# Will this change to a Trainium2 kernel pass its check?

The kernel runs 3 model parts in a row (pythia1b, helium, granmoe) on the 8 cores of one Trainium2 chip. It is written with Tile and Bass and kept as a source tree under src/, which a build step joins into one file. The check builds it, runs it in the instruction-level simulator with the race detector on, and compares the outputs with a reference. The source before the change passes.

## The change

~~~diff
--- a/src/helium/gate.py
+++ b/src/helium/gate.py
@@ -19,6 +19,7 @@
             if i == 0:
                 wait(nc.tensor, bank.free)
             inst = step(k, f, bank.f, i)
+    between[K - LAST](k.pe.up(inst))
     wait(nc.tensor, *gains[K - LAST:], k.mark["weights", K - LAST])
     marks = []
     for f, bank in enumerate(banks):
--- a/src/helium/plan.py
+++ b/src/helium/plan.py
@@ -16,7 +16,7 @@
         self.seen = a("small", 9472, "h_seen", [1, 16], BF, (10, 10))
         self.h = [a("part", 3072 * j, f"h{j}", [P, 8, ROWS], BF, (8, 8)) for j in range(2)]
         self.hid = [a("hid", 384 * f, f"h_hid{f}", [P, ROWS], BF, (8, 9)) for f in range(len(FF))]
-        self.part = [a("part", 6144 + 3072 * j, f"h_part{j}", [P, 8, ROWS], BF, (9, 10)) for j in range(2)]
+        self.part = [a("part", 3072 * j, f"h_part{j}", [P, 8, ROWS], BF, (9, 10)) for j in range(2)]
         self.recv = [a("late", 3072 * j, f"h_recv{j}", [P, 8, ROWS], BF, (9, 11)) for j in range(2)]
         self.own = [a("small", 7680 + 384 * j, f"h_own{j}", [P, ROWS], BF, (10, 11)) for j in range(2)]
         self.first_rows = [a(*at, f"h_first_rows{t}", [96, 8, P], BF, (10, 11)) for t, at in enumerate((("mlp", 38912), ("small", 384)))]
--- a/src/pythia1b/plan.py
+++ b/src/pythia1b/plan.py
@@ -42,7 +42,7 @@
         self.pt = [a("att", 3840, "pt_early", [P, 2, HALF], BF, (4, 4)), a("att", 13056, "pt_late", [P, 3, HALF], BF, (4, 4))]
         self.mix = [a("att", 1536, "mix_early", [P, 2, HALF], BF, (4, 10)), a("att", 4608, "mix_late", [P, 2, HALF], BF, (4, 5))]
         self.hid = [[a("hid", 3072 * (1 - h) + 384 * f, f"hid{h}{f}", [P, HALF], BF, (4, 5) if h else (6, 10)) for f in range(FF_TILES)] for h in range(2)]
-        self.part = [[a("part", 3072 * j, f"part{h}{j}", [P, 8, HALF], BF, (5, 6) if h else (9, 11)) for j in range(2)] for h in range(2)]
+        self.part = [[a("part", at + 3072 * j, f"part{h}{j}", [P, 8, HALF], BF, life) for j in range(2)] for h, (at, life) in enumerate(((6144, (8.5, 11)), (0, (5, 6))))]
         self.recv = [None, [a("late", 3072 * j, f"recv1{j}", [P, 8, HALF], BF, (0, 6)) for j in range(2)]]
         self.recv[0] = [a(*at, f"recv0{j}", [P, 8, HALF], BF, life) for j, (at, life) in enumerate(((("att", 2304), (7, 11)), (("mlp", 24576), (10, 11))))]
         self.y = [a("late", 6144 + 3072 * j, f"y{j}", [P, 8, HALF], BF, (0, 10)) for j in range(2)]
--- a/src/schedule.py
+++ b/src/schedule.py
@@ -105,19 +105,22 @@
         wait(nc.scalar, done)
         total = helium_norm.squares(k, s)
         roots = []
-        made = gate.products(k, s, gains, {
-            6: lambda _: rows.turn(k, s, p.own[LATE], (0, 1), p.rows[LATE], p.rows[LATE][:, :, 0]),
-            10: lambda _: roots.append(helium_norm.root(k, s, total)),
-        })
+        between = {i: (lambda _, j=j: early_tile(k, s, j)) for j, i in enumerate((6, 7, 8, 11, 12))}
+        between[9] = lambda _: roots.append(helium_norm.root(k, s, total))
+        between[10] = lambda _: rows.turn(k, s, p.own[LATE], (0, 1), p.rows[LATE], p.rows[LATE][:, :, 0])
+        made = gate.products(k, s, gains, between)
         gate.finish(k, s, made, roots[0])
     rows.send(k, p.late_rows, p.rows[LATE])
     with Section(k) as s:
-        down.tiles(k, s, EARLY, EVEN)
+        down.tiles(k, s, EARLY, EVEN[5:])
         helium_down.tiles(k, s, range(8))
     k.x.scatter_parts(k.he.recv[0][:], k.he.part[0][:])
     with Section(k) as s:
         helium_down.tiles(k, s, range(8, 16))
         output.zeros(k, s)
+def early_tile(k, s, j):
+    wait(k.nc.tensor, k.mark["hid", EARLY, 7])
+    down.tiles(k, s, EARLY, EVEN[j:j + 1], k.nc.scalar)
 def odd_weights(k, s, here, up_done):
     wait(k.nc.sync, here)
     marks = k.stream.run(s, helium_load.gate_up(k, 1))
~~~

## Review

The change moves five early down tiles into gate.products and shifts the offsets of the part tiles. This look is to find what stands around the changed section of src/schedule.py and after it.

~~~text
$ cat -n src/schedule.py | sed -n '81,160p'
81	        down.tiles(k, s, LATE, ODD[4:])
82	    k.x.scatter_parts(p.recv[LATE][1][:], p.part[LATE][1][:])
83	def late_exchange(k):
84	    p = k.py
85	    with Section(k) as s:
86	        up.tiles(k, s, EARLY, (0,))
87	        wait(k.nc.vector, k.mark["hid", EARLY, 0])
88	        fold.tile_on_dve(k, s, LATE, 0)
89	        up.tiles(k, s, EARLY, (1, 2))
90	        wait(k.nc.sync, (k.pe, k.pe.n))
91	        k.stream.run(s, granmoe_load.cache(k, "v")[2:])
92	        up.tiles(k, s, EARLY, (3, 4, 5, 6))
93	        fold.tile(k, s, LATE, 1)
94	    for j in range(2):
95	        k.x.gather_tiles(p.y[j][:], p.own[LATE][j][:])
96	def helium(k):
97	    nc, p = k.nc, k.py
98	    with Section(k) as s:
99	        bank, done = up.product(k, s, EARLY, 7)
100	        gains = helium_norm.gains(k, s, 0)
101	        up.finish(k, s, EARLY, 7, bank, done)
102	        odd_weights(k, s, gains[0], done)
103	        gains += helium_norm.gains(k, s, 1)
104	        nc.scalar.preload_act_table(ACT.Sqrt)
105	        wait(nc.scalar, done)
106	        total = helium_norm.squares(k, s)
107	        roots = []
108	        made = gate.products(k, s, gains, {
109	            6: lambda _: rows.turn(k, s, p.own[LATE], (0, 1), p.rows[LATE], p.rows[LATE][:, :, 0]),
110	            10: lambda _: roots.append(helium_norm.root(k, s, total)),
111	        })
112	        gate.finish(k, s, made, roots[0])
113	    rows.send(k, p.late_rows, p.rows[LATE])
114	    with Section(k) as s:
115	        down.tiles(k, s, EARLY, EVEN)
116	        helium_down.tiles(k, s, range(8))
117	    k.x.scatter_parts(k.he.recv[0][:], k.he.part[0][:])
118	    with Section(k) as s:
119	        helium_down.tiles(k, s, range(8, 16))
120	        output.zeros(k, s)
121	def odd_weights(k, s, here, up_done):
122	    wait(k.nc.sync, here)
123	    marks = k.stream.run(s, helium_load.gate_up(k, 1))
124	    for half in range(2):
125	        k.mark["weights", 8 + 4 * half] = marks[2 * half:2 * half + 2]
126	    for engine in (k.nc.sync, k.nc.gpsimd):
127	        wait(engine, up_done)
128	    k.stream.run(s, helium_load.down(k) + granmoe_load.output(k))
129	    wait(k.nc.sync, keys.pad(k, s))
130	    k.stream.run(s, granmoe_load.cache(k, "k") + granmoe_load.projections(k))
131	def granmoe(k):
132	    p, he = k.py, k.he
133	    with Section(k) as s:
134	        down.tiles(k, s, EARLY, ODD[:1])
135	        warm.fill(k, s, 10)
136	        helium_fold.tile(k, s, 0)
137	    k.x.send(k.gr.y1[:], he.own[0][:, LAST], repeat="R p t -> S p R t")
138	    k.x.scatter_parts(he.recv[1][:], he.part[1][:])
139	    k.x.scatter_parts(p.recv[EARLY][0][:], p.part[EARLY][0][:])
140	    with Section(k) as s:
141	        k.nc.scalar.preload_act_table(ACT.Sqrt)
142	        down.tiles(k, s, EARLY, ODD[1:2])
143	        rows.turn_one(k, s, he.own[0], he.first_rows)
144	        down.tiles(k, s, EARLY, ODD[2:6])
145	        h, squared = granmoe_norm.rows(k, s)
146	        root = granmoe_norm.root(k, s, squared)
147	        there = granmoe_project.emit(k, s, h, root)
148	    rows.send_one(k, he.first_rows)
149	    with Section(k) as s:
150	        down.tiles(k, s, EARLY, ODD[6:7])
151	        new, _ = granmoe_project.turn(k, s, there)
152	        down.tiles(k, s, EARLY, ODD[7:])
153	        folded = helium_fold.tile_on_dve(k, s, 1)
154	        helium_fold.arrived(k, s)
155	    k.x.scatter_parts(p.recv[EARLY][1][:], p.part[EARLY][1][:])
156	    with Section(k) as s:
157	        turned = keys.pairs(k, s, range(6))
158	        rows.turn(k, s, he.own, (1,), he.rows, he.rows[:, :, 0], folded)
159	        early = fold.tile(k, s, EARLY, 0)
160	        wait(k.nc.sync, turned[5])
~~~

Lines 81 to 160 showed helium at 96 to 120: the gate products, then the rows.send at 113, then the early down section. Next: how does gate.products use the between callbacks, the banks and the marks?

~~~text
$ cat -n src/helium/gate.py | sed -n '1,70p'
1	from src.common.names import ACT, ALU, P
2	from src.common.order import wait
3	from src.helium.config import FF, K, ROWS
4	LAST = 4
5	def step(k, f, out, i):
6	    nc, p, n = k.nc, k.he, FF[f]
7	    j, r = divmod(i, 8)
8	    for h, w in enumerate((p.w_gate, p.w_up)):
9	        inst = nc.tensor.matmul(out[0:n, ROWS * h:ROWS * (h + 1)], lhsT=w[j][:, r, P * f:P * f + n], rhs=p.h[j][:, r, :], start=i + h == 0, stop=i == K - 1, skip_group_check=True)
10	    return inst
11	def products(k, s, gains, between):
12	    nc, p = k.nc, k.he
13	    banks = k.banks.hold(s, len(FF))
14	    for i in range(K - LAST):
15	        if i in between:
16	            between[i](k.pe.up(inst))
17	        wait(nc.tensor, gains[i], k.mark.get(("weights", i)))
18	        for f, bank in enumerate(banks):
19	            if i == 0:
20	                wait(nc.tensor, bank.free)
21	            inst = step(k, f, bank.f, i)
22	    wait(nc.tensor, *gains[K - LAST:], k.mark["weights", K - LAST])
23	    marks = []
24	    for f, bank in enumerate(banks):
25	        for i in range(K - LAST, K):
26	            inst = step(k, f, bank.f, i)
27	        marks.append(k.pe.up(inst))
28	    s.frees(marks[-1], *p.w_gate, *p.w_up, *p.h)
29	    k.banks.release(banks)
30	    return list(zip(banks, marks))
31	def scale(k, f, bank, done, root):
32	    nc, p, n = k.nc, k.he, FF[f]
33	    g, u = p.g[f % 2], p.u[f % 2]
34	    wait(nc.vector, done, root, k.mark.get(("g", f % 2)))
35	    m = k.dve.up(nc.vector.tensor_tensor(out=g[0:n], in0=bank.f[0:n, 0:ROWS], in1=p.root[0:n], op=ALU.mult))
36	    wait(nc.scalar, m)
37	    b = k.act.up(nc.scalar.activation(out=g[0:n], in_=g[0:n], func=ACT.Silu))
38	    bank.free = k.dve.up(nc.vector.tensor_tensor(out=u[0:n], in0=bank.f[0:n, ROWS:2 * ROWS], in1=p.root[0:n], op=ALU.mult))
39	    return b, bank.free
40	def multiply(k, s, f, *marks):
41	    nc, p, n = k.nc, k.he, FF[f]
42	    g, u = p.g[f % 2], p.u[f % 2]
43	    wait(nc.vector, *marks)
44	    there = k.dve.up(nc.vector.tensor_tensor(out=p.hid[f][0:n], in0=g[0:n], in1=u[0:n], op=ALU.mult))
45	    k.mark["g", f % 2] = there
46	    s.frees(there, p.hid[f], g, u, p.root)
47	def finish(k, s, made, root):
48	    before = None
49	    for f, (bank, done) in enumerate(made):
50	        marks = scale(k, f, bank, done, root)
51	        if before:
52	            multiply(k, s, *before)
53	        before = (f, *marks)
54	    multiply(k, s, *before)
~~~

The lines so far show that gate.products receives the between callbacks. This look asks how down.tiles takes its engine argument, which banks it opens, and what it frees.

~~~text
$ cat -n src/pythia1b/down.py | sed -n '1,60p'
1	from src.common import evacuate, matmul
2	from src.common.names import P
3	from src.pythia1b.config import FF_TILES, HALF, HEAD_TILES
4	def tile(k, s, half, d, engine):
5	    nc, p = k.nc, k.py
6	    bank = k.banks.next(s)
7	    cols = slice(d * P, (d + 1) * P)
8	    pairs = [(p.w_o[:, m, cols], p.mix[half][:, m, :]) for m in range(HEAD_TILES)]
9	    pairs += [(p.w_down[f // 2][:, f % 2, cols], p.hid[half][f][:]) for f in range(FF_TILES)]
10	    done = matmul.group(k, bank, bank.f[:, 0:HALF], pairs)
11	    there = evacuate.copy(k, engine or (nc.scalar if d // 2 % 2 else nc.vector), bank, done, p.part[half][d % 2][:, d // 2, :], bank.f[:, 0:HALF])
12	    s.frees(there, p.part[half][d % 2])
13	    k.mark["down"] = there
14	    return done
15	def tiles(k, s, half, which, engine=None):
16	    p = k.py
17	    for d in which:
18	        done = tile(k, s, half, d, engine)
19	    s.frees(done, p.w_o, *p.w_down, p.mix[half], *p.hid[half])
20	    return done
~~~

src/helium/gate.py lines 13 to 30 showed that products holds len(FF) banks until line 29; src/pythia1b/down.py line 6 takes banks.next and line 12 frees part. Next: which banks remain for next while the gate products hold theirs?

~~~text
$ cat -n src/common/banks.py | sed -n '1,40p'
1	from src.common.names import BF, F32, P
2	class Bank:
3	    def __init__(self, nc, i):
4	        self.tensor = nc.alloc_psum_tensor(f"bank{i}", [P, 512], F32)
5	        self.f = self.tensor[:]
6	        self.b = self.tensor[:].bitcast(BF)
7	        self.free = None
8	class Banks:
9	    def __init__(self, nc):
10	        self.ring = [Bank(nc, i) for i in range(8)]
11	        self.turn = 0
12	    def next(self, section):
13	        bank = self.ring[self.turn % len(self.ring)]
14	        self.turn += 1
15	        section.banks[bank.tensor.name] = bank
16	        return bank
17	    def hold(self, section, n):
18	        held = [self.next(section) for _ in range(n)]
19	        self.ring, self.turn = [bank for bank in self.ring if bank not in held], 0
20	        return held
21	    def release(self, held):
22	        self.ring, self.turn = self.ring + held, 0
~~~

src/common/banks.py showed that hold removes its banks from the ring and restarts turn, so next serves the rest. Next: do src/helium/config.py's FF and K fix how many banks remain and whether index 12 is K minus LAST?

~~~text
$ cat -n src/helium/config.py | sed -n '1,20p'
1	ROWS, K = 192, 16
2	FF = [128] * 6 + [112]
3	UNITS = sum(FF)
4	EPS = 1e-6
5	LAST = slice(168, 192)
~~~

src/helium/config.py has seven FF entries and K of 16, so hold leaves 1 bank of the 8 in the ring and index 12 is K minus LAST. Next: what do up, wait, Section.frees and the section's end do?

~~~text
$ cat -n src/common/order.py | sed -n '1,70p'
1	class Count:
2	    def __init__(self, tc, name):
3	        self.name, self.sem = name, tc.alloc_semaphore(name)
4	        self.n = 0
5	        self.entry = 0
6	        self.seen = {}
7	    def up(self, inst, after=None, by=1):
8	        if after is not None and after[1] > after[0].entry:
9	            inst.wait_op(after[0].sem, after[1] - after[0].entry, "sem-ge")
10	        inst.then_inc(self.sem, by)
11	        self.n += by
12	        return self, self.n
13	def flat(marks):
14	    for mark in marks:
15	        if isinstance(mark, list):
16	            yield from flat(mark)
17	        elif mark is not None:
18	            yield mark
19	def wait(engine, *marks):
20	    for mark in flat(marks):
21	        count, value = mark
22	        if value > count.entry and value > count.seen.get(engine, 0):
23	            engine.wait_ge(count.sem, value - count.entry)
24	            count.seen[engine] = value
25	class Section:
26	    def __init__(self, k):
27	        self.k, self.done, self.last, self.constants = k, {}, {}, {}
28	    def __enter__(self):
29	        for count in self.k.counts:
30	            count.entry = count.n
31	            count.seen = {}
32	        self.guard = self.k.tc.tile_critical(done=self.done)
33	        self.guard.__enter__()
34	        self.banks = {}
35	        self.k.section = self
36	        return self
37	    def frees(self, mark, *tensors):
38	        count, value = mark
39	        assert value > count.entry, "a mark from before this section"
40	        for t in tensors:
41	            before = self.last.get((t.name, count.name))
42	            self.last[t.name, count.name] = (count, max(value, before[1] if before else 0), t)
43	    def __exit__(self, *exc):
44	        if exc[0] is None:
45	            for bank in self.banks.values():
46	                for mark in flat([bank.free]):
47	                    if mark[1] > mark[0].entry:
48	                        self.frees(mark, bank.tensor)
49	            for count, value, t in self.last.values():
50	                self.done.setdefault((count.sem, value - count.entry), []).append(t[:])
51	            for count in self.k.counts:
52	                if count.n > count.entry:
53	                    self.done.setdefault((count.sem, count.n - count.entry), [])
54	            if self.done:
55	                self.done[next(iter(self.done))].extend(t[:] for t in self.constants.values())
56	            self.k.section = None
57	        return self.guard.__exit__(*exc)
~~~

src/common/order.py showed that wait skips marks at or below the section's entry and values already seen by that engine; frees keeps the highest value per tensor and count. Next: what does copy in the common folder wait for and set?

~~~text
$ grep -rnE '.*' src/common/evacuate.py
1:from src.common.names import ALU
2:from src.common.order import wait
3:def copy(k, engine, bank, ready, out, in_):
4:    wait(engine, ready)
5:    if engine is k.nc.scalar:
6:        bank.free = k.act.up(engine.copy(out=out, in_=in_))
7:    else:
8:        bank.free = k.dve.up(engine.tensor_copy(out=out, in_=in_))
9:    return bank.free
10:def add_tensor(k, bank, ready, out, in_, other, column=None):
11:    nc = k.nc
12:    wait(nc.vector, ready)
13:    if column is None:
14:        inst = nc.vector.tensor_tensor(out=out, in0=in_, in1=other, op=ALU.add)
15:    else:
16:        inst = nc.vector.scalar_tensor_tensor(out=out, in0=in_, scalar=column, in1=other, op0=ALU.add, op1=ALU.add)
17:    bank.free = k.dve.up(inst)
18:    return bank.free
~~~

src/common/order.py lines 19 to 24 showed how marks become waits. The neighbouring question is what matmul.group waits for before its first matmul and which mark it returns.

~~~text
$ grep -rnE '.*' src/common/matmul.py
1:from src.common.order import wait
2:def group(k, bank, out, pairs, *marks):
3:    nc = k.nc
4:    wait(nc.tensor, bank.free, *marks)
5:    last = len(pairs) - 1
6:    for i, (left, right) in enumerate(pairs):
7:        inst = nc.tensor.matmul(out, lhsT=left, rhs=right, start=i == 0, stop=i == last)
8:    return k.pe.up(inst)
~~~

src/common/matmul.py waits for bank.free on the tensor engine, and evacuate.copy on nc.scalar waits for the product and counts k.act. Next: which byte ranges and lifetimes does src/pythia1b/plan.py give to the tiles around part?

~~~text
$ cat -n src/pythia1b/plan.py | sed -n '1,75p'
1	from src.common.names import BF, F32, P
2	from src.pythia1b.config import FF_TILES, HALF, K, Q, ROWS
3	class Plan:
4	    def __init__(self, k):
5	        a = k.arena.place
6	        self.w_k = a("early", 0, "w_k", [P, K, 256], BF, (0, 2))
7	        self.w_q = a("early", 8192, "w_q", [P, K, 256], BF, (0, 2))
8	        self.w_v = a("early", 16384, "w_v", [P, K, 256], BF, (0, 2))
9	        self.x = [a("early", 24576 + 4096 * i, f"x{i}", [P, 2048], BF, (0, 1)) for i in range(3)]
10	        self.xt = a("early", 36864, "xt", [P, K, ROWS], BF, (1, 2))
11	        self.ha = a("early", 49152, "ha", [P, K, ROWS + 2], BF, (1, 2))
12	        self.hm = a("hm", 0, "hm", [P, K, ROWS + 2], BF, (1, 6))
13	        self.w_o = a("mlp", 0, "w_o", [P, 2, 2048], BF, (0, 10))
14	        self.w_up = [a("mlp", 8192 * (1 + i), f"w_up{i}", [P, 4, 1024], BF, (0, 6)) for i in range(4)]
15	        self.w_down = [a("mlp", 8192 * (5 + i), f"w_down{i}", [P, 2, 2048], BF, (0, 10)) for i in range(4)]
16	        self.stats = a("att", 14208, "stats", [P, 2, 4, 6], F32, (1, 2))
17	        self.sums = a("att", 14400, "sums", [P, 2], F32, (1, 2))
18	        self.junk = a("att", 5376, "junk", [P, 2048], BF, (1, 1))
19	        self.mv = a("att", 14496, "mv", [P, 2, 3], F32, (1, 2))
20	        self.var = a("att", 14528, "var", [P, 2, 2], F32, (1, 2))
21	        self.split = a("att", 14560, "split", [P, 2, 2, 3], BF, (1, 2))
22	        self.mean = a("part", 6144, "mean_bc", [P, ROWS], F32, (2, 8))
23	        self.root = a("part", 7680, "root_bc", [P, ROWS], F32, (2, 8))
24	        self.tmp = [a("part", 9216 + 1536 * i, f"tmp{i}", [P, ROWS], F32, (2, 2)) for i in range(2)]
25	        self.pre = [a("part", 9216 + 768 * i, f"pre{i}", [P, HALF], F32, (3, 8)) for i in range(4)]
26	        self.folded = a("const", 1632, "folded", [P, 14, 2], F32, (2, 6))
27	        self.up_bias = a("const", 1760, "up_bias", [P, FF_TILES, 2], F32, (2, 6))
28	        self.soft = a("const", 1536, "soft", [Q, 4, 4], F32, (3, 4))
29	        self.bias = a("const", 1600, "bias_od", [P, 2], F32, (0, 11))
30	        self.xc = a("att", 2304, "xc", [P, 3, 256], BF, (1, 6))
31	        self.angle_rows = a("att", 1536, "angle_rows", [Q, 2, P], BF, (0, 1))
32	        self.angles = a("part", 2048, "angles", [Q, 4, 4, 32], BF, (0, 2))
33	        self.xct = a("att", 0, "xct", [P, 2, ROWS], BF, (0, 11))
34	        self.cos = a("att", 3840, "cos", [64, ROWS], BF, (0, 2))
35	        self.sin = a("att", 4608, "sin", [64, ROWS], BF, (0, 2))
36	        self.k = a("att", 5376, "k", [P, 2, ROWS], BF, (2, 4))
37	        self.q = a("att", 6912, "q", [P, 2, ROWS], BF, (2, 4))
38	        self.v = a("att", 8448, "v", [P, 3, 256], BF, (2, 4))
39	        self.vt = a("part", 0, "vt", [P, 2, ROWS], BF, (2, 4))
40	        self.turn = a("att", 9984, "turn", [64, 2, ROWS], F32, (2, 2))
41	        self.p = [a("att", 9984 + 768 * i, f"p{i}", [Q, ROWS], BF, (3, 4)) for i in range(4)]
42	        self.pt = [a("att", 3840, "pt_early", [P, 2, HALF], BF, (4, 4)), a("att", 13056, "pt_late", [P, 3, HALF], BF, (4, 4))]
43	        self.mix = [a("att", 1536, "mix_early", [P, 2, HALF], BF, (4, 10)), a("att", 4608, "mix_late", [P, 2, HALF], BF, (4, 5))]
44	        self.hid = [[a("hid", 3072 * (1 - h) + 384 * f, f"hid{h}{f}", [P, HALF], BF, (4, 5) if h else (6, 10)) for f in range(FF_TILES)] for h in range(2)]
45	        self.part = [[a("part", 3072 * j, f"part{h}{j}", [P, 8, HALF], BF, (5, 6) if h else (9, 11)) for j in range(2)] for h in range(2)]
46	        self.recv = [None, [a("late", 3072 * j, f"recv1{j}", [P, 8, HALF], BF, (0, 6)) for j in range(2)]]
47	        self.recv[0] = [a(*at, f"recv0{j}", [P, 8, HALF], BF, life) for j, (at, life) in enumerate(((("att", 2304), (7, 11)), (("mlp", 24576), (10, 11))))]
48	        self.y = [a("late", 6144 + 3072 * j, f"y{j}", [P, 8, HALF], BF, (0, 10)) for j in range(2)]
49	        self.own = [[a("small", 6144 + 768 * (1 - h) + 384 * j, f"own{h}{j}", [P, HALF], BF, (5, 11)) for j in range(2)] for h in range(2)]
50	        self.seen = a("const", 1824, "seen", [1, 16], BF, (0, 1))
51	        self.acc = [a("early", 29824, "acc0", [P, 4, HALF], F32, (10, 10)), a("early", 56320, "acc1", [P, 4, HALF], F32, (6, 6))]
52	        self.rows = [[a("mlp", 16384 + 4096 * j, f"rows0{j}", [Q, 2, 8, P], BF, (10, 11)) for j in range(2)], a("small", 8448, "rows1", [Q, 2, 1, 256], BF, (6, 11))]
53	        self.late_rows = k.nc.dram_tensor("late_rows", [Q, 2, 8, 256], BF)
~~~

src/pythia1b/plan.py put mean_bc, root_bc and pre at 6144, 7680 and 9216 in part until step 8, and the change puts part0 at 6144 from 8.5. Next: how does src/common/arena.py test phases and order tiles that share bytes?

~~~text
$ cat -n src/common/arena.py | sed -n '1,60p'
1	from concourse import mybir
2	from src.common.names import BF, F32
3	REGIONS = {
4	    "const": 2752,
5	    "late": 12288,
6	    "small": 12064,
7	    "mlp": 73728,
8	    "early": 61504,
9	    "hm": 12352,
10	    "att": 14592,
11	    "hid": 6144,
12	    "part": 12288,
13	    "tail": 5120,
14	}
15	class Arena:
16	    def __init__(self, nc):
17	        self.nc = nc
18	        self.base, at = (nc.sbuf_base + 31) // 32 * 32, 0
19	        self.guard = nc.sbuf_tensor("arena", [128, sum(REGIONS.values())], mybir.dt.uint8)
20	        self.guard.__enter__()
21	        self.start = {}
22	        for name, size in REGIONS.items():
23	            self.start[name] = at
24	            at += size
25	        self.placed = []
26	    def close(self):
27	        self.guard.__exit__(None, None, None)
28	    def place(self, region, at, name, shape, dtype, phases):
29	        size = {BF: 2, F32: 4}[dtype]
30	        for n in shape[1:]:
31	            size *= n
32	        assert at % 32 == 0 and at + size <= REGIONS[region], (name, at, size, REGIONS[region])
33	        lo = self.start[region] + at
34	        for other, a, b, life in self.placed:
35	            if lo < b and a < lo + size:
36	                assert phases[0] > life[1] or life[0] > phases[1], f"{name} {phases} meets {other} {life}"
37	        self.placed.append((name, lo, lo + size, phases))
38	        return self.nc.alloc_sbuf_tensor_at(name, shape, dtype, offset=self.base + lo)
~~~

src/common/arena.py line 36 only asserts that phases are apart; 8.5 exceeds 8, so the assertion holds there and orders nothing at run time. Next: which engine last reads pre, and what does the hid mark cover?

~~~text
$ cat -n src/pythia1b/up.py | sed -n '1,60p'
1	from src.common import matmul
2	from src.common.names import ACT, ALU, P
3	from src.common.order import wait
4	from src.pythia1b import norm
5	from src.pythia1b.config import HALF, K, LATE, columns
6	def product(k, s, half, f):
7	    p = k.py
8	    bank = k.banks.next(s)
9	    first = columns(half).start
10	    n = HALF + 2 if half == LATE else HALF
11	    pairs = [(p.w_up[c // 4][:, c % 4, f * P:(f + 1) * P], p.hm[:, c, first:first + n]) for c in range(K)]
12	    done = matmul.group(k, bank, bank.f[:, 0:n], pairs)
13	    s.frees(done, p.hm, *p.w_up)
14	    return bank, done
15	def finish(k, s, half, f, bank, done):
16	    nc, p = k.nc, k.py
17	    pre, kept, m = p.pre[f % 4], p.folded[:, 6 + f, :], None
18	    if half == LATE:
19	        wait(nc.vector, done)
20	        m = k.dve.up(nc.vector.tensor_tensor(out=kept, in0=bank.f[:, HALF:HALF + 2], in1=p.up_bias[:, f, :], op=ALU.add))
21	        s.frees(m, p.up_bias)
22	    m = norm.centre(k, bank, done, HALF, columns(half), pre, kept[:, 0:1], m, k.mark.get(("pre", f % 4)))
23	    wait(nc.scalar, m)
24	    there = k.act.up(nc.scalar.activation(out=p.hid[half][f][:], in_=pre[:], func=ACT.Gelu_apprx_tanh, bias=kept[:, 1:2], scale=1.0))
25	    k.mark["hid", half, f] = k.mark["pre", f % 4] = there
26	    s.frees(there, p.hid[half][f], pre, p.folded)
27	    s.frees(m, p.mean, p.root, p.folded)
28	def tiles(k, s, half, which):
29	    for f in which:
30	        finish(k, s, half, f, *product(k, s, half, f))
~~~

src/pythia1b/up.py lines 22 to 27 showed that the hid mark is a scalar count that follows the mark m of norm.centre, after which line 27 frees mean and root. Next: does norm.centre order the reads of mean_bc and root_bc before the mark that it returns?

~~~text
$ cat -n src/pythia1b/norm.py | sed -n '56,80p'
56	    return m
57	def spread(k, s, m):
58	    nc, p = k.nc, k.py
59	    marks = []
60	    for v, out, engine in ((1, p.mean, nc.scalar), (0, p.root, nc.scalar)):
61	        bank = k.banks.next(s)
62	        wait(nc.tensor, bank.free, m)
63	        for i in range(3):
64	            for part in range(2):
65	                column = p.split[:, v, part, i:i + 1].to_broadcast([P, P])
66	                inst = nc.tensor.matmul(bank.f[:, P * i:P * (i + 1)], lhsT=column, rhs=k.use(k.ident)[:], start=part == 0, stop=part == 1)
67	        done = k.pe.up(inst)
68	        marks.append(evacuate.copy(k, engine, bank, done, out[:], bank.f[:, 0:ROWS]))
69	        s.frees(done, p.split)
70	        s.frees(marks[-1], out)
71	    return marks
72	def centre(k, bank, done, n, rows, tmp, weight, *marks):
73	    nc, p = k.nc, k.py
74	    wait(nc.vector, done, *marks)
75	    bank.free = m = k.dve.up(nc.vector.scalar_tensor_tensor(out=tmp[:, 0:n], in0=p.mean[:, rows], scalar=weight, in1=bank.f[:, 0:n], op0=ALU.mult, op1=ALU.add))
76	    return k.dve.up(nc.vector.tensor_tensor(out=tmp[:, 0:n], in0=tmp[:, 0:n], in1=p.root[:, rows], op=ALU.mult), after=m)
~~~

src/pythia1b/norm.py lines 75 and 76 read mean_bc then root_bc, the second after the first by k.dve, and return the later mark. The question is whether the check agrees with a pass.

## Verdict

1. Change: five early down tiles run inside gate.products, copied by nc.scalar. part0 moves to 6144 in part, h_part to 0.
2. Shared bytes: part00 (6144 to 9216) covers mean_bc and root_bc, used in the same section. Formerly part0 was written a section later. Arena.place accepts 8.5 after 8 and orders nothing at run time. norm.centre lines 75 and 76 read both; up.py line 23 makes nc.scalar wait for the later mark before Gelu, whose mark is hid 7. early_tile waits for it and the copy follows. This risk weighs most and is closed.
3. h_part lies on h0 and h1, but is written in later sections; gate.py line 28 frees h. Likewise part01 on pre.
4. Banks: hold takes seven, leaving one for five tiles, root and turn. matmul.group waits for bank.free, set by evacuate.copy or norm line 75. A remaining ring user is weighed as open but unlikely.
5. Order: the waits read name marks emitted earlier, so no cycle appears; key 12 exists and K minus LAST is 12. EVEN[5:] completes the columns.
6. Counts: the pe, act and dve counts rise on one engine each in the lines read; marks are freed at their latest values. It likely passes.

Forecast: passes.

## The check

~~~text
tile_stack_pythia1b_helium_granmoe.py: 49 modules, 1536 lines
Relative error of output 0 in the simulator: 3.685e-03
Relative error of output 1 in the simulator: 4.546e-03
Relative error of output 2 in the simulator: 4.601e-03
1 passed
~~~

## What the pass rests on

The check passed, with relative errors of 3.685e-03 to 4.601e-03, so it agrees with the forecast. Safety rests likely on the wait in early_tile for the hid mark. Next: which lines of src/schedule.py now hold that wait, and does it occur once?

~~~text
$ grep -rnE 'mark\["hid"|def early_tile|early_tile\(|EVEN\[' src/schedule.py
87:        wait(k.nc.vector, k.mark["hid", EARLY, 0])
108:        between = {i: (lambda _, j=j: early_tile(k, s, j)) for j, i in enumerate((6, 7, 8, 11, 12))}
115:        down.tiles(k, s, EARLY, EVEN[5:])
121:def early_tile(k, s, j):
122:    wait(k.nc.tensor, k.mark["hid", EARLY, 7])
123:    down.tiles(k, s, EARLY, EVEN[j:j + 1], k.nc.scalar)
~~~

The grep showed the hid 7 wait once, at line 122 of src/schedule.py, inside early_tile. The first tile at index 6 runs before turn and root, so those give it no order. The question is what the check reports when line 122 is gone.

Line 122 of src/schedule.py makes the tensor engine wait for the scalar Gelu of up.py line 24, which writes hid07 in the same section; the order of the instructions inside that body is left to the kernel. Without it, the first early tile waits for bank.free, the vector mark of norm.py line 75, and for gains, also vector marks, and none of these follows the Gelu. Its last matmul then reads hid07 with no order after that write. The next early tiles, at index 7 and 8, wait for a scalar copy that follows the Gelu, so the first tile is likely the one to race.

~~~diff
--- a/src/schedule.py
+++ b/src/schedule.py
@@ -119,7 +119,6 @@
         helium_down.tiles(k, s, range(8, 16))
         output.zeros(k, s)
 def early_tile(k, s, j):
-    wait(k.nc.tensor, k.mark["hid", EARLY, 7])
     down.tiles(k, s, EARLY, EVEN[j:j + 1], k.nc.scalar)
 def odd_weights(k, s, here, up_done):
     wait(k.nc.sync, here)
~~~

Likely a data race: the race detector names RaceCondition between the tensor engine's read of hid07 and the scalar Gelu that writes it, in the first early tile.

~~~text
tile_stack_pythia1b_helium_granmoe.py: 49 modules, 1535 lines
E   concourse.bass_interp.WorkerRaceCondition: Worker process crashed during simulation: 1 (exit code 1), 2 (exit code 1), 3 (exit code 1), 4 (exit code 1), 5 (exit code 1), 6 (exit code 1), 7 (exit code 1), 8 (exit code 1)
E   Worker 1 raised bass_rust.RaceCondition: Single-core race (core 0)
E   READ(timed_kernel/hid07_165) without proper synchronization with prior op WRITE(timed_kernel/hid07_165) which is Activation instruction #63, but this READ is only synchronized with Activation instructions through #62.
E   Prior Instruction I-1649 : ACT Activation wait:S[act]>=55 out=[dt.bfloat16@timed_kernel/hid07_165_set:[[192, 128], [1, 192]]] in=[dt.float32@timed_kernel/pre3_134_set:[[192, 128], [1, 192]], dt.float32@timed_kernel/folded_135_set+27:[[28, 128], [1, 1]], 1, 0] func=ActivationFunctionType.Gelu_apprx_tanh  update:S[act]++1 layer=timed_kernel
E   Current Instruction I-1808 :  PE Matmult out=[dt.float32@bank4_set:[[512, 128], [1, 192]]] in=[dt.bfloat16@timed_kernel/hid07_165_set:[[192, 128], [1, 192]], dt.bfloat16@timed_kernel/w_down3_120_set+2048:[[4096, 128], [1, 128]]] start_tensor_calc=False stop_tensor_calc=True tile_size=(128, 128) tile_position=(0, 0)  update:S[pe]++1 layer=timed_kernel
E   Prior WRITE AP: PhysicalAccessPattern(ap=[[192, 128], [1, 192]], offset=0, dtype=dt.bfloat16, dynamic_ap_info=None, memref='timed_kernel/hid07_165', memsetref='timed_kernel/hid07_165_set', shape_register=None, bass_ap=None)
E   Current READ AP: PhysicalAccessPattern(ap=[[192, 128], [1, 192]], offset=0, dtype=dt.bfloat16, dynamic_ap_info=None, memref='timed_kernel/hid07_165', memsetref='timed_kernel/hid07_165_set', shape_register=None, bass_ap=None)
E   Shadow view of prior WRITE:1087
E   Shadow view of current READ:1087
E   Prior Instruction Traceback:
E     File "test_sim_stack_pythia1b_helium_granmoe.py", line 1161, in test_tile_stack_pythia1b_helium_granmoe
E       _rtest()
E     File "test_sim_stack_pythia1b_helium_granmoe.py", line 867, in test_tile_stack_pythia1b_helium_granmoe
E       _ret = tile_stack_pythia1b_helium_granmoe_kernel(tc, ins, outs)
E     File "src/main.py:15, in tile_stack_pythia1b_helium_granmoe_kernel
E       schedule__run(tc, ins, outs)
E     File "src/schedule.py:28, in schedule__run
E       schedule__helium(k)
E     File "src/schedule.py:101, in schedule__helium
E       pythia1b_up__finish(k, s, pythia1b_config__EARLY, 7, bank, done)
E     File "src/pythia1b/up.py:24, in pythia1b_up__finish
E       there = k.act.up(nc.scalar.activation(out=p.hid[half][f][:], in_=pre[:], func=common_names__ACT.Gelu_apprx_tanh, bias=kept[:, 1:2], scale=1.0))
E   Current Instruction Traceback:
E     File "test_sim_stack_pythia1b_helium_granmoe.py", line 1161, in test_tile_stack_pythia1b_helium_granmoe
E       _rtest()
E     File "test_sim_stack_pythia1b_helium_granmoe.py", line 867, in test_tile_stack_pythia1b_helium_granmoe
E       _ret = tile_stack_pythia1b_helium_granmoe_kernel(tc, ins, outs)
E     File "src/main.py:15, in tile_stack_pythia1b_helium_granmoe_kernel
E       schedule__run(tc, ins, outs)
E     File "src/schedule.py:28, in schedule__run
E       schedule__helium(k)
E     File "src/schedule.py:111, in schedule__helium
E       made = helium_gate__products(k, s, gains, between)
E     File "src/helium/gate.py:16, in helium_gate__products
E       between[i](k.pe.up(inst))
E     File "src/schedule.py:108, in <lambda>
E       between = {i: (lambda _, j=j: schedule__early_tile(k, s, j)) for j, i in enumerate((6, 7, 8, 11, 12))}
E     File "src/schedule.py:122, in schedule__early_tile
E       pythia1b_down__tiles(k, s, pythia1b_config__EARLY, schedule__EVEN[j:j + 1], k.nc.scalar)
E     File "src/pythia1b/down.py:18, in pythia1b_down__tiles
...
E     File "src/common/matmul.py:7, in common_matmul__group
E       inst = nc.tensor.matmul(out, lhsT=left, rhs=right, start=i == 0, stop=i == last)
E   caused by RuntimeError: in instruction I-1808: OpDebugInfo(OpDebugInfoData { op_name: None, tensorizer_id: None, filename: Some("tile_stack_pythia1b_helium_granmoe.py"), lineno: Some(633), bass_funcname: Some("common_matmul__group"), kernel_name: Some("test_tile_stack_pythia1b_helium_granmoe:timed_kernel"), 
E   (The other workers' errors are in this exception's `raised`, and on stderr.)
1 failed
~~~

## Why

In the changed kernel, five early down tiles run inside gate.products, in the section where the scalar Gelu of src/pythia1b/up.py line 24 writes hid07. The wait in early_tile (src/schedule.py) makes the tensor engine wait on semaphore act for that Gelu. The change passed with this wait; with it removed, all eight workers raised, and worker 1 reported RaceCondition: a PE matmul read hid07 synchronized with Activation instructions only through #62, while #63 wrote it. The runs do not isolate the move of part0 onto mean_bc and root_bc, the single ring bank or the move of h_part onto h0 and h1. To carry away: in these runs, early down tiles' reads of hid07 held in a later section than its Gelu or, within one section, behind a wait on that Gelu, and one raced without that wait.

Read before the verdict: src/schedule.py:81-160, src/helium/gate.py:1-70, src/pythia1b/down.py:1-60, src/common/banks.py:1-40, src/helium/config.py:1-20, src/common/order.py:1-70, src/pythia1b/plan.py:1-75, src/common/arena.py:1-60, src/pythia1b/up.py:1-60, src/pythia1b/norm.py:56-80.
